# Will this change to a Trainium2 kernel pass its check?

The kernel runs 3 model parts in a row (f5, fnetb, gmlpl) on the 8 cores of one Trainium2 chip. It is written with Tile and Bass and kept as a source tree under src/, which a build step joins into one file. The check builds it, runs it in the instruction-level simulator with the race detector on, and compares the outputs with a reference. The source before the change passes.

## The change

~~~diff
--- a/src/common/ffn.py
+++ b/src/common/ffn.py
@@ -43,7 +43,7 @@
         return [self.turn(s, self.hid, blocks, self.hidT, [token]) for blocks in (range(lo, lo + cut), range(lo + cut, hi)) if len(blocks)]
     def run(self, x, wup, bup, n_up, wdown, bdown, n_down, extra=None, take=None, uses=(), warm=0):
         tiles = [self.xT, self.hid, self.hidT, *self.t_ps, *self.up_ps, self.down_ps, x,
-                 wup, bup, wdown, bdown, "ident", *uses, *(["zeros"] if warm else [])]
+                 bup, wdown, bdown, "ident", *uses, *(["zeros"] if warm else [])]
         blocks, zeros = self.W // 128, self.env.consts.zeros
         with Section(self.env, self.tag, tiles) as s:
             cut = (blocks + 1) // 2
@@ -53,6 +53,7 @@
                 gelus.append(self.up(s, c, n_up, wup, bup, ins))
                 if c >= 1:
                     outs += self.turn_hidden(s, c - 1, gelus[c - 1])
+            s.ready(s.last("pe"), wup)
             for _ in range(warm):
                 self.nc.tensor.matmul(self.down_ps[:], zeros[:, 0:128], zeros[:], start=True, stop=True)
             outs += self.turn_hidden(s, len(self.chunks) - 1, gelus[-1])
--- a/src/common/section.py
+++ b/src/common/section.py
@@ -46,6 +46,9 @@
             if self.seen[engine][source] < value:
                 self.engines[engine].wait_ge(self.sems[source], value)
                 self.seen[engine][source] = value
+    def last(self, engine):
+        return engine, self.marked[engine]
     def ready(self, token, *tiles):
+        tiles = [t for tile in tiles for t in (tile.tiles if isinstance(tile, Blocks) else [tile])]
         self.done.setdefault((self.sems[token[0]], token[1]), []).extend(t[:] for t in tiles)
 
--- a/src/f5/config.py
+++ b/src/f5/config.py
@@ -29,8 +29,8 @@
 PLAN = [
     ("condr", 256, "start", "f5_front"), ("cond_t", 512, "start", "f5_front"),
     ("cond_s", 512, "start", "f5_front"), ("cond_c", 32, "start", "f5_front"), ("bmod", 1536, "start", "f5_front"),
-    ("mod_mine", 1536, "start", "f5_front"), ("mod_rows", 1536, "start", "f5_qkv"), ("mod_cols", 192, "f5_qkv", "f5_ffn"),
-    ("mod_scale", 32, "f5_qkv", "f5_ffn"), ("mod_hl", 768, "f5_qkv", "f5_att"), ("mod_pick", 32, "f5_qkv", "f5_att"),
+    ("mod_mine", 1536, "start", "f5_front"), ("mod_rows", 1536, "start", "f5_qkv"), ("mod_cols", 192, "f5_qkv", "f5_early"),
+    ("mod_scale", 32, "f5_qkv", "f5_early"), ("mod_hl", 768, "f5_qkv", "f5_att"), ("mod_pick", 32, "f5_qkv", "f5_att"),
     ("mod1", 32, "f5_qkv", "f5_qkv"), ("mod0", 32, "f5_qkv", "f5_qkv"),
     ("xhat0", 2048, "f5_mod", "f5_qkv"), ("xhat1", 2048, "f5_mod", "f5_qkv"), ("x_st0", 64, "f5_mod", "f5_qkv"),
     ("x_st1", 64, "f5_mod", "f5_qkv"), ("x_mv0", 32, "f5_mod", "f5_qkv"), ("x_mv1", 32, "f5_mod", "f5_qkv"),
@@ -46,7 +46,7 @@
     ("k_a0", 1536, "x1", "f5_att"), ("k_a1", 1536, "x1", "f5_att"),
     ("v_a", 1568, "x1", "f5_att"), ("neg_m", 32, "f5_att", "f5_att"),
     ("p0", 9216, "f5_att", "f5_att"), ("p1", 9216, "f5_att", "f5_att"), ("rec", 64, "f5_att", "f5_att"),
-    ("y_late_all", 6144, "start", "fn1_mix"), ("y_late_end", 2048, "fn1_mix", "gm_in"), ("y_early_all", 4096, "fn1_mix", "gm_in"),
+    ("y_late_all", 6144, "start", "f5_early"), ("y_late_end", 2048, "fn1_mix", "gm_in"), ("y_early_all", 4096, "fn1_mix", "gm_in"),
 ]
 for _g, _b in ((LATE, "f5_ffn"), (EARLY, "f5_early")):
     _n, _w = _g.name, _g.W
--- a/src/f5/layer.py
+++ b/src/f5/layer.py
@@ -4,10 +4,11 @@
 from src.f5.attention import Attention
 from src.f5 import block, config as C, front, modulation, qkv, rope
 BIASES = {"bo": "f5_b_o", "bup": "f5_b_up", "bdown": "f5_b_down"}
+HEAD = [
+    ("start", "mod", modulation.load), ("start", "rope", rope.load), *C.X.entries("f5_x"),
+    *C.WMOD.entries("f5_w_mod"), ("x1", "qkv", qkv.load), *C.WO.entries("f5_w_o"),
+]
 LOADS = [
-    ("start", "mod", modulation.load), ("start", "rope", rope.load), *C.X.entries("f5_x"),
-    *C.WMOD.entries("f5_w_mod"), ("x1", "qkv", qkv.load), 
-    *C.WO.entries("f5_w_o"),
     *C.WUP.entries("f5_w_up"), ("f5_front", "own", lambda env: {g.name: block.load_rows(env, g) for g in (C.LATE, C.EARLY)}),
     *C.WDOWN.entries("f5_w_down"),
 ]
@@ -25,14 +26,15 @@
         next(fills, None)
         next(stage)
     rows = modulation.compute(env, ex, sc, w["wmod"], w["mod"][1])
+    tables = rope.tables(env, *w["rope"])
     for _ in range(2):
         next(fills, None)
         next(stage)
         warm(env, 2)
+    run_to_end(fills)
+    next(stage)
+    warm(env, 2)
     xT = run_to_end(stage)
-    run_to_end(fills)
-    tables = rope.tables(env, *w["rope"])
-    warm(env, 5)
     cols, scale = modulation.columns(env, rows)
     wm, m0 = qkv.scale_rows(env, w["qkv"][0], cols)
     col, row_v = qkv.constants(env, *w["qkv"], m0)
@@ -62,9 +64,8 @@
     y_late = next(late)
     every = ex.gather_rows("y_late_all", y_late[:, 0:768], (0, 1))
     run_to_end(late)
-    y_early = run_to_end(early)
     w["ct"] = fnetb_tables.token_tables(env, w["ct_rows"])
-    return every, y_late, y_early
+    return every, y_late, early
 def send_rest(ex, y_late, y_early):
     ex.gather_rows("y_early_all", y_early[:], (0,))
     ex.gather_rows("y_late_end", y_late[:, 768:1024], (0, 1))
--- a/src/fnetb/config.py
+++ b/src/fnetb/config.py
@@ -9,9 +9,9 @@
 COS_D = Blocks("cd", 6, D, 3, "f5_att", "fn1_mix")
 SIN_D = Blocks("sd", 6, D, 3, "f5_att", "fn1_mix")
 WUP0 = Blocks("wup0", 6, HID, 1, ["f5_att"] * 3 + ["f5_out"] * 3, "fn0_ffn")
-WDOWN0 = Blocks("wdown0", 24, D, 4, ["f5_norm"] * 3 + ["f5_early"] * 3, "fn0_ffn")
-WUP1 = Blocks("wup1", 6, MINE, 6, "fn0_mix", "gm_mix")
-WDOWN1 = Blocks("wdown1", 3, D, 3, "fn0_mix", "gm_mix")
+WDOWN0 = Blocks("wdown0", 24, D, 4, ["f5_norm"] * 3 + ["fn0_mix"] * 3, "fn0_ffn")
+WUP1 = Blocks("wup1", 6, MINE, 6, "f5_early", "gm_mix")
+WDOWN1 = Blocks("wdown1", 3, D, 3, "f5_early", "gm_mix")
 WEIGHTS = [COS_D, SIN_D, WUP0, WDOWN0, WUP1, WDOWN1]
 FIRST_BUFFERS = {"x1_all": ([128, 4, D], BF)}
 LAST_BUFFERS = {f"{name}{g}": ([128, 2, D], BF) for g in (1, 0) for name in ("m_all", "part_got", "y1_all")}
@@ -20,10 +20,10 @@
     ("x1_all", 6144, "start", "fn1_mix"), ("x_rows1", 1536, "fn0_ffn", "fn1_mix"), ("m_rows", 1536, "fn1_mix", "gm_mix"),
 ]
 for _s, _m, _f in ((0, "fn0_mix", "fn0_ffn"), (1, "fn1_mix", "fn1_mix")):
-    PLAN += [(f"uT{_s}", 1536, "f5_early" if _s == 0 else _m, _m), (f"fn_tmp{_s}", 1536, _m, _f), (f"x1_{_s}", 768, _m, _f)]
+    PLAN += [(f"uT{_s}", 1536, _m, _m), (f"fn_tmp{_s}", 1536, _m, _f), (f"x1_{_s}", 768, _m, _f)]
     PLAN += norms.plan(f"ln_a{_s}", G, _m, _m)
 PLAN += [(f"{_k}_{_v}0", 768, "f5_norm", "fn0_ffn") for _k in "gb" for _v in "ab"]
-PLAN += [(f"{_k}_a1", 768, "fn0_ffn", "fn1_mix") for _k in "gb"] + [(f"{_k}_b1", 384, "fn0_ffn", "gm_mix") for _k in "gb"]
+PLAN += [(f"{_k}_a1", 768, "f5_early", "fn1_mix") for _k in "gb"] + [(f"{_k}_b1", 384, "f5_early", "gm_mix") for _k in "gb"]
 PLAN += norms.plan("ln_b0", G, "fn0_ffn", "fn0_ffn") + ffn.plan("fn0", W, 1536, "fn0_ffn", "fn0_ffn")
 for _g, _a, _b in ((1, "fn1_ffn", "fn1_ffn"), (0, "fn1_ffn", "gm_mix")):
     PLAN += [(f"m_all{_g}", 3072, "fn1_mix", _b), (f"fn1{_g}_xT", 3072, _a, _b), (f"fn1{_g}_hidT", 1536, _a, _b),
--- a/src/fnetb/layer.py
+++ b/src/fnetb/layer.py
@@ -6,12 +6,12 @@
     *C.WDOWN0.entries("fnetb_w_m0down"), ("f5_norm", "ct_rows", tables.load_token_rows),
     ("f5_norm", "aff0", lambda env: tables.affine(env, 0)),
     *C.WUP1.entries("fnetb_w_m1up"), *C.WDOWN1.entries("fnetb_w_m1down"),
-    ("fn0_ffn", "aff1", lambda env: tables.affine(env, 1)),
+    ("f5_early", "aff1", lambda env: tables.affine(env, 1)),
 ]
 def first(env, ex, every, own, meanwhile):
     w = env.w
     x1 = env.sb("x1_0", [128, C.W])
-    mixing.run(env, 0, every, own, w["ct"], w["cd"], w["sd"], w["aff0"], [(0, x1[:])], ("f5_early", "fn0_mix"))
+    mixing.run(env, 0, every, own, w["ct"], w["cd"], w["sd"], w["aff0"], [(0, x1[:])], ("fn0_mix",))
     meanwhile()
     env.enter("fn0_ffn")
     return ffn_first.run(env, ex, x1, w["wup0"], w["wdown0"], w["bup0"], w["bdown0"], w["aff0"])
--- a/src/gmlpl/config.py
+++ b/src/gmlpl/config.py
@@ -5,9 +5,9 @@
 T, D, WIDE, MINE = 256, 1024, 3072, 384
 EPS = 1e-5
 SHARDS = {"gmlpl_g_s0": (EIGHT,), "gmlpl_b_s0": (EIGHT,), "gmlpl_w_out0": (EIGHT, None)}
-WSIDE = Blocks("wside", 8, MINE, 8, "fn0_mix", "gm_in")
-WGATE = Blocks("wgate", 8, MINE, 8, "fn0_mix", "gm_in")
-WOUT = Blocks("wout", 3, D, 3, "fn0_mix", "gm_out")
+WSIDE = Blocks("wside", 8, MINE, 8, "f5_early", "gm_in")
+WGATE = Blocks("wgate", 8, MINE, 8, "f5_early", "gm_in")
+WOUT = Blocks("wout", 3, D, 3, "f5_early", "gm_out")
 WEIGHTS = [WSIDE, WGATE, WOUT]
 BUFFERS = {"h_all": ([128, 2, D], BF), "side_got": ([96, 128], F32), "part_got": ([128, 2, D], BF), "y2_all": ([128, 2, D], BF)}
 PLAN = [
--- a/src/gmlpl/layer.py
+++ b/src/gmlpl/layer.py
@@ -4,8 +4,8 @@
 from src.gmlpl import enter, leave, spatial, tables
 BIASES = {"bout": "gmlpl_b_out0"}
 LOADS = [
-    ("fn0_mix", "gm_in", tables.input_weights), ("fn1_mix", "gm_norm", tables.norm_rows),
-    ("fn1_mix", "gm_pos", tables.load_token_weights), ("fn0_mix", "gm_out", tables.output_weights),
+    ("f5_early", "gm_in", tables.input_weights), ("fn1_mix", "gm_norm", tables.norm_rows),
+    ("fn1_mix", "gm_pos", tables.load_token_weights), ("f5_early", "gm_out", tables.output_weights),
 ]
 def run(env, ex, y1):
     w = env.w
--- a/src/schedule.py
+++ b/src/schedule.py
@@ -2,13 +2,14 @@
 from src.common.arena import Arena
 from src.common.env import Env
 from src.common.exchange import round_of
+from src.common.order import run as run_to_end
 from src.common.stream import Stream
 from src.common.warm import warm
 from src.f5 import config as f5_config, layer as f5
 from src.fnetb import config as fnetb_config, layer as fnetb
 from src.gmlpl import config as gmlpl_config, layer as gmlpl, tables as gmlpl_tables
-STAGES = ["start", "x0", "x1", "f5_mod", "f5_front", "f5_qkv", "f5_att", "f5_out", "f5_norm", "f5_ffn", "f5_early",
-          "fn0_mix", "fn0_ffn", "fn1_mix", "fn1_ffn", "fn1_early", "gm_in", "gm_mix", "gm_out", "end"]
+STAGES = ["start", "x0", "x1", "f5_mod", "f5_front", "f5_qkv", "f5_att", "f5_out", "f5_norm", "f5_ffn",
+          "fn0_mix", "fn0_ffn", "f5_early", "fn1_mix", "fn1_ffn", "fn1_early", "gm_in", "gm_mix", "gm_out", "end"]
 LIMIT = 212800
 def run(tc, ins, outs):
     plan = consts.PLAN + f5_config.PLAN + fnetb_config.PLAN + gmlpl_config.PLAN
@@ -16,17 +17,19 @@
         env = Env(tc, ins, outs, Arena(sbuf, psum, plan, STAGES, LIMIT))
         env.stream = Stream(env)
         biases = {**f5.BIASES, **fnetb.BIASES, **gmlpl.BIASES}
-        env.loads = f5.LOADS + [("x1", name, lambda env, n=name: env.stream.row(n, env.ins[biases[n]])) for name in biases] + [("f5_norm", "late consts", lambda env: env.consts.late(env))] + fnetb.LOADS + gmlpl.LOADS
+        rows = [("f5_mod", name, lambda env, n=name: env.stream.row(n, env.ins[biases[n]])) for name in biases]
+        late = [("f5_norm", "late consts", lambda env: env.consts.late(env))]
+        env.loads = f5.HEAD + rows + f5.LOADS + late + fnetb.LOADS + gmlpl.LOADS
         with tc.manual_schedule():
             with round_of(env, {**f5_config.BUFFERS, **fnetb_config.FIRST_BUFFERS}) as ex:
                 env.consts = consts.Consts(env, lambda: env.enter("start"))
                 env.enter("x0")
                 env.enter("x1")
-                every, late, early = f5.run(env, ex)
-                y0 = every
-                warm(env, 4)
-                every, own = fnetb.first(env, ex, every, late, lambda: f5.store_late(env, y0))
-                warm(env, 24)
+                y0, late, early = f5.run(env, ex)
+                warm(env, 8)
+                every, own = fnetb.first(env, ex, y0, late, lambda: f5.store_late(env, y0))
+                env.enter("f5_early")
+                early = run_to_end(early)
             with round_of(env, {**f5_config.REST_BUFFERS, **fnetb_config.LAST_BUFFERS, **gmlpl_config.BUFFERS}) as ex:
                 rows = fnetb.second_mixing(env, every, own)
                 tail(env, ex, rows, late, early)
~~~

## Review

The change moves stages, loads and a completion token in the feed-forward section. This read opens section.py; what does a Section open at its start, and what does ready record for each tile?

~~~text
$ cat -n src/common/section.py | sed -n '1,50p'
1	from src.common.stream import Blocks, Row
2	SETS = 3
3	class Section:
4	    def __init__(self, env, name, tiles):
5	        self.env, self.nc, self.name, self.tiles = env, env.nc, name, []
6	        for tile in tiles:
7	            self.touch(tile)
8	        if not hasattr(env, "section_sems"):
9	            env.section_sems = [{e: env.tc.alloc_semaphore(f"sec{i}_{e}") for e in ("pe", "act", "dve")} for i in range(SETS)]
10	            env.sections = 0
11	        self.sems = env.section_sems[env.sections % SETS]
12	        env.sections += 1
13	        self.engines = {"pe": env.nc.tensor, "act": env.nc.scalar, "dve": env.nc.vector}
14	        self.marked = dict.fromkeys(self.sems, 0)
15	        self.seen = {e: dict.fromkeys(self.sems, 0) for e in self.sems}
16	        self.done = {}
17	    def __enter__(self):
18	        self.guard = self.env.tc.tile_critical(name=self.name, done=self.done)
19	        self.guard.__enter__()
20	        return self
21	    def __exit__(self, *error):
22	        for engine, n in self.marked.items():
23	            if n and not error[0]:
24	                self.done.setdefault((self.sems[engine], n), []).extend(t[:] for t in self.tiles)
25	        return self.guard.__exit__(*error)
26	    def touch(self, used):
27	        if isinstance(used, str):
28	            used = [getattr(self.env.consts, used)]
29	        elif isinstance(used, Row):
30	            used = [used.tile, self.env.consts.ones]
31	        elif isinstance(used, Blocks):
32	            used = used.tiles
33	        else:
34	            used = [used]
35	        self.tiles += [tile for tile in used if all(tile is not t for t in self.tiles)]
36	    def mark(self, engine, instruction):
37	        instruction.then_inc(self.sems[engine], 1)
38	        self.marked[engine] += 1
39	        return engine, self.marked[engine]
40	    def need(self, engine, *tokens):
41	        latest = {}
42	        for token in tokens:
43	            if token is not None:
44	                latest[token[0]] = max(latest.get(token[0], 0), token[1])
45	        for source, value in latest.items():
46	            if self.seen[engine][source] < value:
47	                self.engines[engine].wait_ge(self.sems[source], value)
48	                self.seen[engine][source] = value
49	    def ready(self, token, *tiles):
50	        self.done.setdefault((self.sems[token[0]], token[1]), []).extend(t[:] for t in tiles)
~~~

These lines showed that section.py opens a tile_critical with done. This read opens ffn.py; which engine reads wup, and where do its reads stand against the new call of ready?

~~~text
$ cat -n src/common/ffn.py | sed -n '1,65p'
1	from src.common import packed
2	from src.common.env import ACT, BF
3	from src.common.section import Section
4	def pick(xT, groups, blocks):
5	    n = 128 // groups
6	    return lambda k: xT[:, k % blocks, n * (k // blocks):n * (k // blocks) + n]
7	class Ffn:
8	    def __init__(self, env, tag, groups, width, hidden, banks):
9	        self.env, self.nc, self.tag, self.G, self.W, self.H = env, env.nc, tag, groups, width, hidden
10	        self.chunks = [(at, min(512, hidden - at)) for at in range(0, hidden, 512)]
11	        self.t_ps = [env.ps(f"{tag}_t{i}", banks[i], (128, 4, 128), BF) for i in range(2)]
12	        self.up_ps = [env.ps(f"{tag}_u{i}", banks[2 + i]) for i in range(len(self.chunks))]
13	        self.down_ps = env.ps(f"{tag}_d", banks[5])
14	        self.xT = env.sb(f"{tag}_xT", [128, width // 128, 128])
15	        self.hid, self.hidT = env.sb(f"{tag}_hid", [128, hidden]), env.sb(f"{tag}_hidT", [128, hidden // 128, 128])
16	        self.free, self.turns = [None, None], 0
17	    def turn(self, s, src, blocks, out, tokens, take=None):
18	        i = self.turns % 2
19	        self.turns += 1
20	        ps, engine = self.t_ps[i], ("dve", "act")[i]
21	        s.need("pe", self.free[i], *tokens)
22	        for j in blocks:
23	            mm = self.nc.tensor.transpose(ps[:, j - blocks.start, :], src[:, 128 * j:128 * j + 128], self.env.consts.ident[:])
24	        s.need(engine, s.mark("pe", mm))
25	        if take is None:
26	            copy = self.nc.scalar.copy if engine == "act" else self.nc.vector.tensor_copy
27	            last = copy(out[:, blocks.start:blocks.stop, :], ps[:, 0:len(blocks), :])
28	        else:
29	            for j in blocks:
30	                last = take(engine, j, out[:, j, :], ps[:, j - blocks.start, :])
31	        self.free[i] = s.mark(engine, last)
32	        return self.free[i]
33	    def up(self, s, c, n_k, wup, bup, tokens):
34	        at, size = self.chunks[c]
35	        s.need("pe", *tokens)
36	        mm = packed.rows_by_weight(self.nc, self.up_ps[c], self.G, size, self.H, pick(self.xT, self.G, self.W // 128), wup, n_k, bup, at=at)
37	        s.need("act", s.mark("pe", mm))
38	        return s.mark("act", self.nc.scalar.activation(self.hid[:, at:at + size], self.up_ps[c][:, 0:size], ACT.Gelu_apprx_tanh))
39	    def turn_hidden(self, s, c, token):
40	        at, size = self.chunks[c]
41	        cut = (size // 128 + 1) // 2
42	        lo, hi = at // 128, (at + size) // 128
43	        return [self.turn(s, self.hid, blocks, self.hidT, [token]) for blocks in (range(lo, lo + cut), range(lo + cut, hi)) if len(blocks)]
44	    def run(self, x, wup, bup, n_up, wdown, bdown, n_down, extra=None, take=None, uses=(), warm=0):
45	        tiles = [self.xT, self.hid, self.hidT, *self.t_ps, *self.up_ps, self.down_ps, x,
46	                 wup, bup, wdown, bdown, "ident", *uses, *(["zeros"] if warm else [])]
47	        blocks, zeros = self.W // 128, self.env.consts.zeros
48	        with Section(self.env, self.tag, tiles) as s:
49	            cut = (blocks + 1) // 2
50	            ins = [self.turn(s, x, b, self.xT, [], take) for b in (range(0, cut), range(cut, blocks)) if len(b)]
51	            gelus, outs = [], []
52	            for c in range(len(self.chunks)):
53	                gelus.append(self.up(s, c, n_up, wup, bup, ins))
54	                if c >= 1:
55	                    outs += self.turn_hidden(s, c - 1, gelus[c - 1])
56	            for _ in range(warm):
57	                self.nc.tensor.matmul(self.down_ps[:], zeros[:, 0:128], zeros[:], start=True, stop=True)
58	            outs += self.turn_hidden(s, len(self.chunks) - 1, gelus[-1])
59	            s.need("pe", *outs)
60	            lhs = pick(self.hidT, self.G, self.H // 128)
61	            mm = packed.rows_by_weight(self.nc, self.down_ps, self.G, self.W, self.W, lhs, wdown, n_down, bdown, extra)
62	            s.mark("pe", mm)
63	        return self.down_ps
64	def plan(tag, width, hidden, first, last):
65	    return [(f"{tag}_xT", 2 * width, first, last), (f"{tag}_hid", 2 * hidden, first, last), (f"{tag}_hidT", 2 * hidden, first, last)]
~~~

These lines showed that ffn.py reads wup on the PE. This read opens arena.py; how are offsets chosen from the plan, and what happens when a tile is requested?

~~~text
$ cat -n src/common/arena.py | sed -n '1,42p'
1	import random
2	from concourse import mybir
3	ALIGN = 32
4	BANK = 2048
5	def fit(plan, stages, order):
6	    placed, out = [], {}
7	    for i in order:
8	        name, size, first, last = plan[i]
9	        a, b = stages.index(first), stages.index(last)
10	        size, at = -(-size // ALIGN) * ALIGN, 0
11	        for lo, hi, x, y in sorted(placed):
12	            if x <= b and a <= y and lo < at + size and at < hi:
13	                at = hi
14	        placed.append((at, at + size, a, b))
15	        out[name] = at
16	    return out, max(hi for _, hi, _, _ in placed)
17	def solve(plan, stages, limit):
18	    assert len({e[0] for e in plan}) == len(plan), "two entries share a name"
19	    assert all(stages.index(a) <= stages.index(b) for _, _, a, b in plan), "an entry ends before it starts"
20	    for seed in range(200):
21	        rnd = random.Random(seed)
22	        weight = [e[1] * (1 + (0.5 * rnd.random() if seed else 0)) for e in plan]
23	        out, end = fit(plan, stages, sorted(range(len(plan)), key=lambda i: -weight[i]))
24	        if end <= limit:
25	            return out
26	    raise AssertionError(f"no fit within {limit}; bytes per stage: {peaks(plan, stages)}")
27	def peaks(plan, stages):
28	    return {s: sum(size for _, size, a, b in plan if stages.index(a) <= i <= stages.index(b)) for i, s in enumerate(stages)}
29	class Arena:
30	    def __init__(self, sbuf, psum, plan, stages, limit):
31	        self.sbuf, self.psum = sbuf, psum
32	        self.offsets = solve(plan, stages, limit)
33	        self.sizes = {name: size for name, size, _, _ in plan}
34	    def tile(self, name, shape, dtype):
35	        words = 1
36	        for n in shape[1:]:
37	            words *= n
38	        size = words * mybir.dt.size(dtype)
39	        assert size <= self.sizes[name], f"{name}: {size} bytes, {self.sizes[name]} planned"
40	        return self.sbuf.tile(shape, dtype, name=name, offset=self.offsets[name])
41	    def bank(self, name, first, shape=(128, 512), dtype=mybir.dt.float32):
42	        return self.psum.tile(list(shape), dtype, name=name, offset=first * BANK)
~~~

These lines showed that arena.py places by stage lists. In f5/layer.py, where are the generators late and early advanced, and which stages are entered?

~~~text
$ cat -n src/f5/layer.py | sed -n '1,75p'
1	from src.common.order import run as run_to_end
2	from src.common.warm import warm
3	from src.fnetb import tables as fnetb_tables
4	from src.f5.attention import Attention
5	from src.f5 import block, config as C, front, modulation, qkv, rope
6	BIASES = {"bo": "f5_b_o", "bup": "f5_b_up", "bdown": "f5_b_down"}
7	LOADS = [
8	    ("start", "mod", modulation.load), ("start", "rope", rope.load), *C.X.entries("f5_x"),
9	    *C.WMOD.entries("f5_w_mod"), ("x1", "qkv", qkv.load), 
10	    *C.WO.entries("f5_w_o"),
11	    *C.WUP.entries("f5_w_up"), ("f5_front", "own", lambda env: {g.name: block.load_rows(env, g) for g in (C.LATE, C.EARLY)}),
12	    *C.WDOWN.entries("f5_w_down"),
13	]
14	def head(env, ex, heads):
15	    w = env.w
16	    for name in ("f5_mod", "f5_front", "f5_qkv"):
17	        env.enter(name)
18	    stage, fills = front.run(env, w["x"]), qkv.fills(env, heads)
19	    next(stage)
20	    s = modulation.silu(env, w["mod"][0])
21	    next(stage)
22	    sc = modulation.silu_column(env, s)
23	    for _ in range(2):
24	        warm(env, 1)
25	        next(fills, None)
26	        next(stage)
27	    rows = modulation.compute(env, ex, sc, w["wmod"], w["mod"][1])
28	    for _ in range(2):
29	        next(fills, None)
30	        next(stage)
31	        warm(env, 2)
32	    xT = run_to_end(stage)
33	    run_to_end(fills)
34	    tables = rope.tables(env, *w["rope"])
35	    warm(env, 5)
36	    cols, scale = modulation.columns(env, rows)
37	    wm, m0 = qkv.scale_rows(env, w["qkv"][0], cols)
38	    col, row_v = qkv.constants(env, *w["qkv"], m0)
39	    qkv.run(env, xT, wm, col, *tables, heads)
40	    both = modulation.halves(env, rows)
41	    return Attention(env, *heads, xT, wm, row_v), both, (scale, cols[:, 24:32], scale, cols)
42	def run(env, ex):
43	    w = env.w
44	    heads = qkv.open_heads(env)
45	    attention, both, columns = head(env, ex, heads)
46	    env.enter("f5_att")
47	    mixed = attention.run()
48	    got = {name: ex.scatter(f"got_{name}", mixed[name][:]) for name in ("late", "early")}
49	    gates = {g.name: [modulation.spread(env, both, g, m, name, i) for i, (m, name) in enumerate(((2, "gate_a"), (5, "gate_f")))]
50	             for g in (C.LATE, C.EARLY)}
51	    warm(env, 4)
52	    late = block.run(env, C.LATE, got["late"], w["own"]["late"], gates["late"], columns, w, (0, 1, 2, 3, 3, 7), 5)
53	    early = block.run(env, C.EARLY, got["early"], w["own"]["early"], gates["early"], columns, w, (4, 5, 6, 6, 6, 0), 0)
54	    next(late)
55	    env.enter("f5_out")
56	    next(early)
57	    next(late)
58	    env.enter("f5_norm")
59	    next(late)
60	    env.consts.finish(env, w["late consts"])
61	    env.enter("f5_ffn")
62	    y_late = next(late)
63	    every = ex.gather_rows("y_late_all", y_late[:, 0:768], (0, 1))
64	    run_to_end(late)
65	    y_early = run_to_end(early)
66	    w["ct"] = fnetb_tables.token_tables(env, w["ct_rows"])
67	    return every, y_late, y_early
68	def send_rest(ex, y_late, y_early):
69	    ex.gather_rows("y_early_all", y_early[:], (0,))
70	    ex.gather_rows("y_late_end", y_late[:, 768:1024], (0, 1))
71	def store_late(env, every):
72	    block.store(env, C.LATE, every, 0, 768)
73	def store_rest(env, ex):
74	    block.store(env, C.LATE, ex["y_late_end"], 768, 256)
75	    block.store(env, C.EARLY, ex["y_early_all"], 0, 1024)
~~~

The generator named early is now advanced after the first mixing and feed-forward of fnetb. This read opens f5/block.py; which tiles and banks does each stretch of that generator read or write?

~~~text
$ cat -n src/f5/block.py | sed -n '1,65p'
1	from src.common import ffn, norms, packed
2	from src.common.cores import own_rows
3	from src.common.env import ACT, ALU, BF, F32
4	from src.common.warm import warm
5	from src.f5 import config as C
6	def load_rows(env, group):
7	    x = env.sb(f"x_{group.name}", [128, group.W])
8	    env.stream.load(x, own_rows(x, env.ins["f5_x"], group.first, group.n_sets, env.pid, group.G))
9	    return x
10	def turned_mix(env, group, got, banks):
11	    nc = env.nc
12	    mixT = env.sb(f"mixT_{group.name}", [128, 8, group.rows])
13	    for g in range(group.n_sets):
14	        ps = env.ps(f"got_ps{g}_{group.name}", banks[g], (128, 2, 128), BF)
15	        for q in range(2):
16	            nc.tensor.transpose(ps[:, q, :], got[:, 2 * g + q, :], env.consts.ident[:])
17	        out = mixT[:, :, 32 * g:32 * g + 32].rearrange("e r (p q) -> e q r p", q=2)
18	        (nc.scalar.copy if g else nc.vector.tensor_copy)(out, ps[:].rearrange("e q (r p) -> e q r p", r=8))
19	    return mixT
20	def modulated(nc, group, scale, shift):
21	    n, nb = group.rows, group.W // 128
22	    def take(engine, j, out, turned):
23	        for g in range(group.G):
24	            kt, at = nb * g + j, slice(n * g, n * g + n)
25	            if engine == "act":
26	                last = nc.scalar.activation(out[:, at], turned[:, at], ACT.Identity, bias=shift[:, kt:kt + 1], scale=scale[:, kt:kt + 1])
27	            else:
28	                last = nc.vector.tensor_scalar(out[:, at], turned[:, at], scale[:, kt:kt + 1], shift[:, kt:kt + 1], ALU.mult, ALU.add)
29	        return last
30	    return take
31	def run(env, group, got, x, gates, columns, w, banks, keep_warm):
32	    nc, n, W, name = env.nc, group.rows, group.W, group.name
33	    gate_a, gate_f = gates
34	    nb = W // 128
35	    mixT = turned_mix(env, group, got, banks)
36	    ps = env.ps(f"o_ps_{name}", banks[2])
37	    packed.rows_by_weight(nc, ps, group.G, W, W, lambda k: mixT[:, k, :], w["wo"], 8, w["bo"])
38	    yield
39	    tmp, x1 = env.fp(f"tmp_{name}", [128, W]), env.fp(f"x1_{name}", [128, W])
40	    nc.vector.tensor_tensor(tmp[:], ps[:, 0:W], gate_a[:], ALU.mult)
41	    nc.vector.tensor_tensor(x1[:], tmp[:], x[:], ALU.add)
42	    warm(env, keep_warm)
43	    mv = norms.stats(env, x1[:], group.G, f"ln_{name}", banks[0], keep_warm)
44	    norms.rstd(env, mv[:, 1:2], mv[:, 1:2], C.EPS)
45	    h = env.sb(f"h_{name}", [128, W])
46	    nc.vector.tensor_scalar(h[:], x1[:], mv[:, 0:1], mv[:, 1:2], ALU.subtract, ALU.mult)
47	    yield
48	    core = ffn.Ffn(env, name, group.G, W, 2 * W, banks)
49	    ps = core.run(h, w["wup"], w["bup"], 8, w["wdown"], w["bdown"], 16, take=modulated(nc, group, *columns[:2]), uses=columns[2:], warm=keep_warm // 2)
50	    yield
51	    nc.vector.tensor_tensor(tmp[:], ps[:, 0:W], gate_f[:], ALU.mult)
52	    y = env.sb(f"y_{name}", [n, 1024])
53	    for lo, hi in ((0, 512), (512, 768), (768, 1024)):
54	        for g in range(lo // W, -(-hi // W)):
55	            a, b = max(lo, W * g), min(hi, W * g + W)
56	            at, c = slice(n * g, n * g + n), slice(a - W * g, b - W * g)
57	            nc.vector.tensor_tensor(y[:, a:b], tmp[at, c], x1[at, c], ALU.add)
58	        if lo == 512:
59	            yield y
60	    return y
61	def store(env, group, every, first, width):
62	    for g in range(group.n_sets):
63	        lo = 256 * (group.first + g)
64	        rows = env.outs[0][lo:lo + 256, first:first + width].rearrange("(p q) c -> p q c", q=2)
65	        env.nc.sync.dma_start(rows, every[:, 2 * g:2 * g + 2, 0:width])
~~~

The read of f5/layer.py showed that early has passed only its first yield when f5.run now returns, so o_ps_early in bank 6 of block.py line 36 must survive fnetb.first. This read opens ffn_first.py; which PSUM banks does the first fnetb feed-forward take?

~~~text
$ cat -n src/fnetb/ffn_first.py | sed -n '1,12p'
1	from src.common import ffn, norms, packed
2	from src.fnetb import config as C
3	def run(env, ex, x1, wup, wdown, bup, bdown, affine):
4	    nc, ident = env.nc, env.consts.ident
5	    own = lambda g: packed.picks(ident, x1, 64, C.W, range(64), C.W * g, C.W)
6	    core = ffn.Ffn(env, "fn0", C.G, C.W, 1536, (0, 1, 4, 5, 6, 2))
7	    ps = core.run(x1, wup, bup, 6, wdown, bdown, 24, own, warm=2)
8	    mv = norms.stats(env, ps[:, 0:C.W], C.G, "ln_b0", 3)
9	    x = env.sb("x_rows1", [64, C.D])
10	    tmp = env.fp("fn_tmp0", [128, C.W])
11	    norms.apply(env, norms.rows_of(x, 2, C.W), ps[:, 0:C.W], mv, C.EPS, affine["gb"][:], affine["bb"][:], tmp[:])
12	    return ex.gather_rows("x1_all", x[:], (0, 1)), x
~~~

The reads showed fn0_u2 in bank 6 (ffn_first.py line 6, three chunks), the bank of o_ps_early, requested before block.py line 40 reads it. The change imports the order code into schedule.py to finish early. This read opens order.py; how does run drive a generator that has already passed its first yield, and what value does it return?

~~~text
$ cat -n src/common/order.py | sed -n '1,25p'
1	def run(stage):
2	    while True:
3	        try:
4	            next(stage)
5	        except StopIteration as end:
6	            return end.value
7	def interleave(*stages):
8	    live, values = dict(enumerate(stages)), {}
9	    while live:
10	        for i in list(live):
11	            try:
12	                next(live[i])
13	            except StopIteration as end:
14	                values[i] = end.value
15	                del live[i]
16	    return [values[i] for i in range(len(stages))]
17	def weave(steps, **stages):
18	    values = {}
19	    for letter in steps:
20	        try:
21	            next(stages[letter])
22	        except StopIteration as end:
23	            values[letter] = end.value
24	    assert values.keys() == stages.keys(), "a stage has steps left"
25	    return [values[letter] for letter in stages]
~~~

order.py returns the generator's value. Each tile is given a fixed offset in arena.py lines 40 and 42, and the reaction of Tile to overlap decides between a wait and a bad read. What do the docs state about overlapping tiles, release and a manual schedule?

~~~text
$ grep -rnE 'overlap|releas|deadlock|manual_schedule|offset=' docs
(library or docs, not printed)
~~~

The grep in docs pointed to 02-tile.md, lines 29 and 48. This read opens that page; what does Tile do when a later tile takes the bytes of one that still gets a read afterwards?

~~~text
$ cat -n docs/trainium-docs/programming-models/02-tile.md | sed -n '26,105p'
(library or docs, not printed)
~~~

Line 48 of 02-tile.md stated that a tile placed with offset= gets its first write after the last use of each tile that was written before it on the same bytes. Whether manual_schedule keeps program order on each engine decides the outcome; what does the page state about manual_schedule?

~~~text
$ grep -rnE 'manual_schedule|program order|order of the (calls|program)|Deadlock' docs/trainium-docs/programming-models/02-tile.md
(library or docs, not printed)
~~~

Line 184 of 02-tile.md stated that inside a manual_schedule region without engines= every engine keeps the written order, and line 206 that the compile stops where an instruction needs a pool slot which nothing but a later instruction on its own engine frees. The head in f5/layer.py now calls next on the front stage once more after the fills, so the count of yields matters. This read opens front.py; how many yields does the generator have?

~~~text
$ cat -n src/f5/front.py | sed -n '1,30p'
1	from src.common import norms
2	from src.common.env import ALU, BF, F32
3	from src.f5 import config as C
4	def statistics(env, x, i):
5	    nc = env.nc
6	    st = env.sb(f"x_st{i % 2}", [128, 2, 6], F32)
7	    for u in range(2):
8	        nc.vector.bn_stats(st[:, u, :], x(i, 512 * u, 512))
9	    mv = env.sb(f"x_mv{i % 2}", [128, 2], F32)
10	    nc.vector.bn_aggr(mv[:], st[:].rearrange("p a b -> p (a b)"))
11	    norms.rstd(env, mv[:, 1:2], mv[:, 1:2], C.EPS)
12	    return mv
13	def turn(env, x, i, mv, xT):
14	    nc = env.nc
15	    xhat = env.sb(f"xhat{i % 2}", [128, C.D])
16	    nc.vector.tensor_scalar(xhat[:], x(i, 0, C.D), mv[:, 0:1], mv[:, 1:2], ALU.subtract, ALU.mult)
17	    ps = env.ps("x_t", 2 + i % 2, (128, 8, 128), BF)
18	    for j in range(8):
19	        nc.tensor.transpose(ps[:, j, :], xhat[:, 128 * j:128 * j + 128], env.consts.ident[:])
20	    nc.scalar.copy(xT[:, :, 128 * i:128 * i + 128], ps[:])
21	def run(env, x):
22	    xT = env.sb("xT", [128, 8, C.T])
23	    mv = statistics(env, x, 0)
24	    yield
25	    for i in range(6):
26	        ahead = statistics(env, x, i + 1) if i < 5 else None
27	        turn(env, x, i, mv, xT)
28	        mv = ahead
29	        yield
30	    return xT
~~~

Front.py lines 24 and 29 give seven yields. The hazard that weighs most is PSUM bank 6, held by o_ps_early across fnetb.first. Does the changed kernel stop on that wait?

## Verdict

1. The change returns early from f5.run after its first yield and finishes it after fnetb.first; it also moves loads, stages and rope.tables, and lets the up weights go sooner.
2. Head: front.py lines 24 and 29 give seven yields, so seven next calls and run_to_end still return xT. This is closed for the count of yields.
3. wup: ready names the last PE mark after all up calls, and turn_hidden has no wup read (ffn.py lines 39 to 43). This is closed.
4. PSUM: block.py line 36 places o_ps_early in bank 6 (banks (4, 5, 6, 6, 6, 0)) and line 37 writes it; line 40 reads it on DVE after the yield. Before, f5.run ran early to its end, ahead of fnetb.first. Now ffn_first.py line 6 puts its third up tile, fn0_u2, in bank 6 in between.
5. Tile makes the first write of fn0_u2 wait for the last use of o_ps_early. That DVE read is written after the DVE copies of fn0, and manual_schedule keeps the written order. The fn0 section needs bank 6 from a later instruction, so the build likely reports a cycle: deadlock.

Forecast: deadlock.

## The check

~~~text
tile_stack_f5_fnetb_gmlpl.py: 35 modules, 1461 lines
E   concourse.bass_interp.DeadlockException: Deadlock detected!
E   Tile wup1.0_1619 (needed by I-2887, InstRemoteWaitInc from src/common/stream.py:23) is waiting for a slot of tag 'offset=18432 bytes=4608 bufs=1 align_bytes=32' of pool 'sbuf' (bufs=1); live tiles on the bytes of that tag's free slots: wdown0.0_1142.
E   Tile fn0_u2_1446 (needed by I-2871, InstRemoteWaitInc from src/common/section.py:19) is waiting for a slot of tag 'offset=12288 bytes=2048 bufs=1 align_bytes=32' of pool 'psum' (bufs=1); all of that tag's slots are held by o_ps_early_1071.
E   If the tiles on a line above must be live at the same time, raise bufs= for their tag or give some of them another tag.
E   If tiles on the same bytes must be live at the same time, give one of them other bytes, for example with offset= or a larger ring window.
Core 0 deadlocked waiting for tile slot wup1.0_1619 (space=SB, bytes=589824, tag=Some("offset=18432 bytes=4608 bufs=1 align_bytes=32_sbuf_95")) in I-2887
Core 0 deadlocked waiting for tile slot fn0_u2_1446 (space=PSUM, bytes=262144, tag=Some("offset=12288 bytes=2048 bufs=1 align_bytes=32_psum_98")) in I-2871
(cores stuck: [0]; every core's waits and its program are in check.log)
1 failed
~~~

## Finding the cause

The check answered with a deadlock: fn0_u2 waits for bank 6, whose slots o_ps_early holds, and wup1.0 waits for wdown0.0. check.log may list what each engine waits for; which waits name these tiles?

~~~text
$ grep -rnE 'o_ps_early|fn0_u|wdown0\.0|wup1\.0|slot' check.log
1:INFO:   [tile-sched] seeded slot tags at schedule_block entry: 222
3625:Core 0 deadlocked waiting for tile slot wup1.0_1619 (space=SB, bytes=589824, tag=Some("offset=18432 bytes=4608 bufs=1 align_bytes=32_sbuf_95")) in instruction I-2887
3626:Core 0 deadlocked waiting for tile slot fn0_u2_1446 (space=PSUM, bytes=262144, tag=Some("offset=12288 bytes=2048 bufs=1 align_bytes=32_psum_98")) in instruction I-2871
4174:I-1145:  SP DMACopy out=[sym_ap(wdown0.0_1142)] in=[sym_ap(fnetb_w_m0down)] queue=qSPDynamicHW mode=Copy oob_is_err=True cce_op=AluOpType.bypass single_packet=False ant_dge_precooked=True  update:S[stream18]+=16 layer=timed_kernel
4337:I-1462:  PE Matmult no_sync_deps=[I-1461] out=[sym_ap(fn0_u0_1444)] in=[sym_ap(bias_144), sym_ap(ones_151)] start_tensor_calc=True stop_tensor_calc=False tile_size=(32, 64) tile_position=(0, 0)  layer=timed_kernel
4338:I-1463:  PE Matmult no_sync_deps=[I-1462] out=[sym_ap(fn0_u0_1444)] in=[sym_ap(bias_144), sym_ap(ones_151)] start_tensor_calc=True stop_tensor_calc=False tile_size=(32, 64) tile_position=(0, 64)  layer=timed_kernel
4339:I-1464:  PE Matmult no_sync_deps=[I-1463] out=[sym_ap(fn0_u0_1444)] in=[sym_ap(wup0.0_650), sym_ap(fn0_xT_1448)] start_tensor_calc=False stop_tensor_calc=False tile_size=(128, 64) tile_position=(0, 0)  layer=timed_kernel
4340:I-1465:  PE Matmult no_sync_deps=[I-1464] out=[sym_ap(fn0_u0_1444)] in=[sym_ap(wup0.0_650), sym_ap(fn0_xT_1448)] start_tensor_calc=False stop_tensor_calc=False tile_size=(128, 64) tile_position=(0, 64)  layer=timed_kernel
4341:I-1466:  PE Matmult no_sync_deps=[I-1465] out=[sym_ap(fn0_u0_1444)] in=[sym_ap(wup0.1_655), sym_ap(fn0_xT_1448)] start_tensor_calc=False stop_tensor_calc=False tile_size=(128, 64) tile_position=(0, 0)  layer=timed_kernel
4342:I-1467:  PE Matmult no_sync_deps=[I-1466] out=[sym_ap(fn0_u0_1444)] in=[sym_ap(wup0.1_655), sym_ap(fn0_xT_1448)] start_tensor_calc=False stop_tensor_calc=False tile_size=(128, 64) tile_position=(0, 64)  layer=timed_kernel
4343:I-1468:  PE Matmult no_sync_deps=[I-1467] out=[sym_ap(fn0_u0_1444)] in=[sym_ap(wup0.2_660), sym_ap(fn0_xT_1448)] start_tensor_calc=False stop_tensor_calc=False tile_size=(128, 64) tile_position=(0, 0)  layer=timed_kernel
4344:I-1469:  PE Matmult no_sync_deps=[I-1468] out=[sym_ap(fn0_u0_1444)] in=[sym_ap(wup0.2_660), sym_ap(fn0_xT_1448)] start_tensor_calc=False stop_tensor_calc=False tile_size=(128, 64) tile_position=(0, 64)  layer=timed_kernel
4345:I-1470:  PE Matmult no_sync_deps=[I-1469] out=[sym_ap(fn0_u0_1444)] in=[sym_ap(wup0.3_1051), sym_ap(fn0_xT_1448)] start_tensor_calc=False stop_tensor_calc=False tile_size=(128, 64) tile_position=(0, 0)  layer=timed_kernel
4346:I-1471:  PE Matmult no_sync_deps=[I-1470] out=[sym_ap(fn0_u0_1444)] in=[sym_ap(wup0.3_1051), sym_ap(fn0_xT_1448)] start_tensor_calc=False stop_tensor_calc=False tile_size=(128, 64) tile_position=(0, 64)  layer=timed_kernel
[cut]
~~~

The check named bank 6 (offset 12288 over 2048 bytes) as one of two stuck slots. One possible cure is a bank for fn0_u2 that is free inside the fn0 section; which requests for bank 3 in fnetb stand around that section?

~~~text
$ grep -rnE 'norms\.stats\(|Ffn\(|\.ready\(|\"y_ps|env\.ps\(f?\"[a-z_{}]+\", [0-9]\b' src
src/gmlpl/tables.py:23:    ps = env.ps("wpos_ps", 7, (128, 2, 2, 128), BF)
src/gmlpl/enter.py:9:    ps = env.ps("in_ps", 0)
src/gmlpl/enter.py:16:    mv = norms.stats(env, ps[:, 0:256], 4, "ln_in", 1, 4)
src/gmlpl/spatial.py:27:        s.ready(b.free[i], row)
src/gmlpl/spatial.py:31:    ps = env.ps("side_back", 6, (128, 8, 2, 6))
src/gmlpl/spatial.py:49:        ps = env.ps(f"mixed_ps{c}", 3 + c)
src/common/ffn.py:56:            s.ready(s.last("pe"), wup)
src/fnetb/mixing.py:17:    ps = env.ps(f"y_ps{sub}", 2)
src/fnetb/mixing.py:22:    mv = norms.stats(env, ps[:, 0:C.W], C.G, f"ln_a{sub}", 3, 5)
src/fnetb/ffn_first.py:6:    core = ffn.Ffn(env, "fn0", C.G, C.W, 1536, (0, 1, 4, 5, 6, 2))
src/fnetb/ffn_first.py:8:    mv = norms.stats(env, ps[:, 0:C.W], C.G, "ln_b0", 3)
src/fnetb/tables.py:15:    ps = env.ps("ct_ps", 7, (128, 4, 2, 64), BF)
src/fnetb/ffn_last.py:13:    mv = norms.stats(env, ps[:, 0:W], 4, f"ln_b1{g}", banks[1], 3 * g)
src/f5/front.py:17:    ps = env.ps("x_t", 2 + i % 2, (128, 8, 128), BF)
src/f5/rope.py:22:    ps = env.ps("cs_t", 4, (64, 6, 128), BF)
src/f5/rope.py:31:            ps = env.ps(f"{name}_{u}", 4 + 2 * i + u)
src/f5/block.py:43:    mv = norms.stats(env, x1[:], group.G, f"ln_{name}", banks[0], keep_warm)
src/f5/block.py:48:    core = ffn.Ffn(env, name, group.G, W, 2 * W, banks)
src/f5/attention.py:14:        self.s_ps = [env.ps(f"s_ps{i}", 2 * i, (128, 2, 512)) for i in range(2)]
src/f5/attention.py:15:        self.e_ps = [env.ps(f"e_ps{i}", 4 + i, (128, 2, 256)) for i in range(2)]
src/f5/attention.py:16:        self.m_ps, self.o_ps = env.ps("m_ps", 6, (1, 2, 128)), env.ps("o_ps", 7)
src/f5/attention.py:104:                        s.ready(token, self.out["late" if g else "early"])
src/f5/qkv.py:23:    ps = env.ps("c_ps", 0)
src/f5/qkv.py:39:    ps = env.ps("qk_ps", 2 + (2 * i + u) % 2)
src/f5/modulation.py:19:    nc, turned = env.nc, env.ps("mod_t", 0, (128, 8))
src/f5/modulation.py:26:    ps = env.ps("mod_ps", 1)
src/f5/modulation.py:39:    ps = env.ps("mod_c", 0, (128, 3, 16))
~~~

The messages of the check named I-2871 (for fn0_u2) and I-2887 (for wup1.0) as the two stuck instructions; the grep showed bank 3 used by ln_a0 before and ln_b0 after the fn0 section. Does the kernel build and pass once fn0_u2 lies in bank 3?

The message names fn0_u2 waiting for PSUM offset 12288, which is bank 6 of 2048 bytes, held by o_ps_early. The change to f5/layer.py and schedule.py returns early unfinished after its first yield and runs it to the end after fnetb.first. block.py line 36 places o_ps_early in bank 6, line 37 writes it, and its read in line 40 is now written after ffn_first.py line 6, whose third up tile also takes bank 6. The first write of fn0_u2 waits for that read; under manual_schedule that read is behind the DVE work of fn0, so neither can go. wup1.0 follows from it, likely because it lies on wdown0.0, which fn0 still needs. Bank 3 is free here: mixing.py line 22 uses it before fn0, ffn_first.py line 8 after.

~~~diff
--- a/src/fnetb/ffn_first.py
+++ b/src/fnetb/ffn_first.py
@@ -3,7 +3,7 @@
 def run(env, ex, x1, wup, wdown, bup, bdown, affine):
     nc, ident = env.nc, env.consts.ident
     own = lambda g: packed.picks(ident, x1, 64, C.W, range(64), C.W * g, C.W)
-    core = ffn.Ffn(env, "fn0", C.G, C.W, 1536, (0, 1, 4, 5, 6, 2))
+    core = ffn.Ffn(env, "fn0", C.G, C.W, 1536, (0, 1, 4, 5, 3, 2))
     ps = core.run(x1, wup, bup, 6, wdown, bdown, 24, own, warm=2)
     mv = norms.stats(env, ps[:, 0:C.W], C.G, "ln_b0", 3)
     x = env.sb("x_rows1", [64, C.D])
~~~

The build likely gets past both stuck tiles, since bank 6 keeps o_ps_early until its DVE read and bank 3 is freed by ln_a0 before fn0 starts. The run then likely passes the race detector and the comparison with the reference.

~~~text
tile_stack_f5_fnetb_gmlpl.py: 35 modules, 1461 lines
Relative error of output 0 in the simulator: 2.514e-03
Relative error of output 1 in the simulator: 4.560e-03
Relative error of output 2 in the simulator: 5.998e-03
1 passed
~~~

## Why

The change to f5/layer.py and schedule.py suspends early after its first yield and finishes it after fnetb.first. block.py line 36 places o_ps_early in PSUM bank 6, line 37 writes it, and line 40 reads it on DVE after that yield. In between, ffn_first.py line 6 gave fn0_u2 bank 6, and fn0's DVE copies are written before that read. The build stopped with "Deadlock detected!", naming fn0_u2 as waiting for the slot held by o_ps_early, and wup1.0 as waiting on the bytes of wdown0.0. Moving only fn0_u2, to bank 3, made the check pass without an edit for wup1.0. In these runs the build stopped where o_ps_early's read was written after fn0_u2's use of its bank, and the check passed where that read came first or fn0_u2 had another bank.

Read before the verdict: src/common/section.py:1-50, src/common/ffn.py:1-65, src/common/arena.py:1-42, src/f5/layer.py:1-75, src/f5/block.py:1-65, src/fnetb/ffn_first.py:1-12, src/common/order.py:1-25, docs/trainium-docs/programming-models/02-tile.md:26-105, src/f5/front.py:1-30.
